# Will this change to a Trainium2 kernel pass its check?

The kernel runs 3 model parts in a row (fnetb, mingru, cerebras) on the 8 cores of one Trainium2 chip. It is written with Tile and Bass and kept as a source tree under src/, which a build step joins into one file. The check builds it, runs it in the instruction-level simulator with the race detector on, and compares the outputs with a reference. The source before the change passes.

## The change

~~~diff
--- a/src/common/banks.py
+++ b/src/common/banks.py
@@ -5,7 +5,7 @@
 COLUMNS = 0
 FLIP = (3, 2)
 MLP, FNETB_OUT, MLP_OUT = (0, 1, 2, 3), (6, 7), (4, 5)
-GATES, GATES_EARLY = (0, 1, 2, 3, 4, 5), (6, 7)
+GATES, GATES_EARLY = (0, 1, 2, 3, 4), (6, 7)
 OUT, OUT_FLIP = (4, 5), (2, 3)
 KEYS = (6, 7, 2, 3)
 CHAIN = (0, 1, 2, 3)
--- a/src/common/consts.py
+++ b/src/common/consts.py
@@ -38,7 +38,13 @@
             nc.vector.memset(table[:], 0.0)
         at = 0
         for name, n, length in columns:
-            nc.scalar.dma_start(out=self.coltab[at : at + n, 0:length], in_=ins[name].rearrange("(n f) -> n f", n=n))
+            if isinstance(n, tuple):
+                spans, n = n, len(n)
+                for i, (first, count) in enumerate(spans):
+                    spot = self.coltab[at + i : at + i + 1, 0:count]
+                    nc.scalar.dma_start(out=spot, in_=ins[name][first : first + count].unsqueeze(0))
+            else:
+                nc.scalar.dma_start(out=self.coltab[at : at + n, 0:length], in_=ins[name].rearrange("(n f) -> n f", n=n))
             self.where[name] = (at, n, length)
             at += n
         assert at <= 128
--- a/src/mingru/config.py
+++ b/src/mingru/config.py
@@ -1,10 +1,11 @@
 from src.common.layer import EIGHT
 D, CH, FF, EPS = 768, 192, 2048, 1e-6
-KD, KF, P, NB = D // 128, FF // 128, 96, 2
+KD, KF = D // 128, FF // 128
+BLOCKS = ((128, 64), (0, 128))
 CHUNKS = 2
 PER = KF // CHUNKS
 SHARDS = {"mingru_w_y": (None, EIGHT), "mingru_w_u": (None, EIGHT), "mingru_w_f": (None, EIGHT), "mingru_b_u": (EIGHT,), "mingru_b_f": (EIGHT,)}
-COLUMNS = [("mingru_b_u", 2, 96), ("mingru_b_f", 2, 96), ("mingru_g_m", 6, 128)]
+COLUMNS = [("mingru_b_u", BLOCKS, 128), ("mingru_b_f", BLOCKS, 128), ("mingru_g_m", 6, 128)]
 LANES = [("mingru_g_a", 6)]
 ROW_PARTS = [[("mingru_b_o", 0, D)]]
 
--- a/src/mingru/flow.py
+++ b/src/mingru/flow.py
@@ -2,9 +2,8 @@
 from src.common.norm import ACT
 from src.common.rows import EARLY
 from src.mingru import gates, mlp
-from src.mingru.config import NB
 def scan(env):
-    gates.bias(env)
+    gates.prepare(env)
     gates.gates(env)
     norm.table(env, ACT.Sqrt)
 def rest(env, between):
--- a/src/mingru/gates.py
+++ b/src/mingru/gates.py
@@ -2,26 +2,31 @@
 from src.common import banks, exchange, pe
 from src.common.pipeline import Pipeline
 from src.common.rows import blocks, places
-from src.mingru.config import KD, NB, P
+from src.mingru.config import BLOCKS, KD
 ALU = mybir.AluOpType
 ACT = mybir.ActivationFunctionType
-def bias(env):
-    env.nc.vector.tensor_scalar(env.arena["m.bf"][:], env.consts.col("mingru_b_f"), 1.5, 0.5, ALU.add, ALU.mult)
-    env.nc.vector.tensor_scalar(env.arena["m.bu"][:], env.consts.col("mingru_b_u"), -1.0, None, ALU.mult)
+def prepare(env):
+    a, nc = env.arena, env.nc
+    nc.vector.tensor_scalar(a["m.bf"][:], env.consts.col("mingru_b_f"), 1.5, 0.5, ALU.add, ALU.mult)
+    nc.vector.tensor_scalar(a["m.bu"][:], env.consts.col("mingru_b_u"), -1.0, None, ALU.mult)
+    first, n = BLOCKS[0]
+    for i, w in enumerate("fy"):
+        nc.vector.tensor_copy(a["m.wfy"][:, :, i, :], a[f"m.w{w}"][:, :, first : first + n])
 class Columns:
     def __init__(self, env, p, i, b, n, shape, before):
         a, slot = env.arena, i % 2
         self.env, self.p, self.i, self.b, self.n, self.shape = env, p, i, b, n, shape
         self.last, self.same = [*before, None, None][:2]
-        self.keep, self.side, self.trail = (a[f"m.{t}{slot}"][:, b, 0:n] for t in ("keep", "side", "trail"))
-        self.feed = a["m.feed"][:, b, 0:n]
+        self.p_ = slice(0, BLOCKS[b][1])
+        self.keep, self.side, self.trail = (a[f"m.{t}{slot}"][self.p_, b, 0:n] for t in ("keep", "side", "trail"))
+        self.feed = a["m.feed"][self.p_, b, 0:n]
     def run(self, who, ins, *marks):
         self.p.wait(who, *marks)
         return self.p.step(who, ins())
     def keep_gate(self, f, product):
-        act, half, b = self.env.nc.scalar.activation, self.env.consts.number[0.5][0:P], self.b
+        act, half, b = self.env.nc.scalar.activation, self.env.consts.number[0.5][self.p_], self.b
         gone = self.same and self.same.scanned
-        bias = self.env.arena["m.bf"][:, b : b + 1]
+        bias = self.env.arena["m.bf"][self.p_, b : b + 1]
         self.f_read = self.run("act", lambda: act(self.keep, f, ACT.Tanh, bias=bias, scale=0.5), product, gone)
         self.kept = self.run("act", lambda: act(self.keep, self.keep, ACT.Identity, bias=half, scale=0.5), self.f_read)
     def side_gate(self, y, product):
@@ -31,48 +36,57 @@
         v, a, b = self.env.nc.vector, self.env.arena, self.b
         feed = lambda: v.scalar_tensor_tensor(self.feed, self.keep, 1.0, u, ALU.subtract, ALU.mult)
         self.u_read = self.run("dve", feed, product, self.kept, self.last and self.last.scanned)
-        first = self.last.trail[:, self.last.n - 1 : self.last.n] if self.last else a["m.bu"][:, b : b + 1]
+        first = self.last.trail[:, self.last.n - 1 : self.last.n] if self.last else a["m.bu"][self.p_, b : b + 1]
         run = lambda: v.tensor_tensor_scan(self.trail, self.keep, self.feed, first, ALU.mult, ALU.subtract)
         self.scanned = self.run("dve", run, self.u_read, self.same and self.same.zed)
-        z, shape, bias = places(a[f"m.z{b}"])[self.i], self.shape, self.env.consts.col("mingru_b_u", b)
+        z, shape, bias = places(a[f"m.z{b}"])[self.i], self.shape, self.env.consts.col("mingru_b_u", b)[self.p_]
         both = lambda: v.scalar_tensor_tensor(z, shape(self.trail), bias, shape(self.side), ALU.add, ALU.mult)
         self.zed = self.run("dve", both, self.scanned, self.y_read)
-NAMES = ("hT", "wy", "wf", "wu", "bf", "bu", "feed", *(f"{t}{i}" for t in ("keep", "side", "trail") for i in range(2)))
-GROUPS = [(b, w) for b in range(NB) for w in ("wf", "wu", "wy")]
-NARROW = {("wf", 0): (0, 0), ("wy", 0): (0, 1), ("wf", 1): (0, 2), ("wy", 1): (0, 3), ("wu", 0): (1, 0), ("wu", 1): (1, 1)}
+NAMES = ("hT", "wy", "wf", "wu", "wfy", "bf", "bu", "feed", *(f"{t}{i}" for t in ("keep", "side", "trail") for i in range(2)))
+GROUPS = [(0, "fy"), (0, "u"), (1, "f"), (1, "u"), (1, "y")]
+NARROW = [(0, 0), (1, 0), (0, 1), (1, 1), (0, 2)]
 def gates(env):
     a = env.arena
-    wide = [a.bank(b, (P, 448)) for b in banks.GATES]
-    narrow = [a.bank(b, (P, 4, 128)) for b in banks.GATES_EARLY]
+    wide = [a.bank(b, (128, 448)) for b in banks.GATES]
+    narrow = [a.bank(b, (128, 4, 128)) for b in banks.GATES_EARLY]
     (n0, shape0, rhs0), (n1, shape1, rhs1), (_, _, rhs2) = blocks(a["m.hT"])
     with Pipeline(env, "gates", [*(a[f"m.{n}"] for n in NAMES), a["k.cols"], a["k.numbers"], *wide]) as p:
         def product(out, g, rhs, start=True):
-            b, w = GROUPS[g]
-            pairs = [(a[f"m.{w}"][:, k, b * P : (b + 1) * P], rhs(k)) for k in range(KD)]
-            return p.step("pe", pe.chain(env, out, pairs, start=start, skip_group_check=True))
-        spots = [NARROW[w, b] for b, w in GROUPS]
-        first = [narrow[i][:, j, :] for i, j in spots]
-        second = [bank[:] for bank in wide]
-        early = [product(shape0(first[g]), g, rhs0, start=spots[g][1] == 0) for g in range(6)]
-        marks = [product(shape1(second[g]), g, rhs1) for g in range(6)]
-        last = [max((m for m, s in zip(early, spots) if s[0] == i), key=lambda m: m.count) for i in range(2)]
-        before = consume(env, p, 0, (n0, shape0), first, [last[i] for i, _ in spots], [()] * NB)
+            (b, w), (first, n) = GROUPS[g], BLOCKS[GROUPS[g][0]]
+            both = w == "fy"
+            weights = lambda k: a["m.wfy"][:, k].rearrange("p i c -> p (i c)") if both else a[f"m.w{w}"][:, k, first : first + n]
+            pairs = [(weights(k), rhs(k)) for k in range(KD)]
+            return p.step("pe", pe.chain(env, out(slice(0, 128 if both else n)), pairs, start=start, skip_group_check=True))
+        spot = lambda g: (lambda rows: shape0(narrow[NARROW[g][0]][rows, NARROW[g][1], :]))
+        second = lambda g: (lambda rows: shape1(wide[g][rows, :]))
+        every = range(len(GROUPS))
+        early = [product(spot(g), g, rhs0, start=NARROW[g][1] == 0) for g in every]
+        marks = [product(second(g), g, rhs1) for g in every]
+        last = [[m for m, (i, _) in zip(early, NARROW) if i == bank][-1] for bank in range(2)]
+        taken = [narrow[i][:, j, :] for i, j in NARROW]
+        before = consume(env, p, 0, (n0, shape0), taken, [last[i] for i, _ in NARROW], [()] * len(BLOCKS))
         for bank, mark in zip(narrow, (before[1][0].y_read, before[1][0].u_read)):
             p.release(bank, mark)
-        before = consume(env, p, 1, (n1, shape1), second, marks, before)
+        taken = [bank[:] for bank in wide]
+        before = consume(env, p, 1, (n1, shape1), taken, marks, before)
         marks = []
         for g, (b, w) in enumerate(GROUPS):
-            p.wait("pe", getattr(before[b][0], f"{w[1]}_read"))
-            marks.append(product(shape1(second[g]), g, rhs2))
-        before = consume(env, p, 2, (n1, shape1), second, marks, before)
-        for b in range(NB):
+            p.wait("pe", getattr(before[b][0], f"{w[-1]}_read"))
+            marks.append(product(second(g), g, rhs2))
+        before = consume(env, p, 2, (n1, shape1), taken, marks, before)
+        for b in range(len(BLOCKS)):
             p.transfer((a[f"m.zall{b}"][:], a[f"m.z{b}"][:]), before[b][0].zed, **exchange.SWAP)
 def consume(env, p, i, columns, inputs, products, before):
     now = []
-    for b in range(NB):
-        one, at = Columns(env, p, i, b, *columns, before[b]), {w: g for g, (c, w) in enumerate(GROUPS) if c == b}
-        for w, gate in (("wf", one.keep_gate), ("wy", one.side_gate), ("wu", one.scan)):
-            gate(inputs[at[w]], products[at[w]])
+    for b, (_, n) in enumerate(BLOCKS):
+        one = Columns(env, p, i, b, *columns, before[b])
+        at = {w: (inputs[g], products[g]) for g, (c, w) in enumerate(GROUPS) if c == b}
+        if "fy" in at:
+            both, product = at["fy"]
+            at.update(f=(both[0:n], product), y=(both[n : 2 * n], product))
+        one.keep_gate(at["f"][0][0:n], at["f"][1])
+        one.side_gate(at["y"][0][0:n], at["y"][1])
+        one.scan(at["u"][0][0:n], at["u"][1])
         now.append((one, *before[b]))
     return now
 
--- a/src/mingru/load.py
+++ b/src/mingru/load.py
@@ -1,8 +1,9 @@
-from src.mingru.config import CHUNKS, FF, P, PER
+from src.mingru.config import BLOCKS, CHUNKS, FF, PER
 def gates(env):
     return [[(env.arena[f"m.w{n}"][:], env.ins[f"mingru_w_{n}"].rearrange("(p k) c -> p k c", p=128))] for n in "yfu"]
 def out(env):
-    return [[(env.arena["m.wo"][:], env.ins["mingru_w_o"].rearrange("(c p) d -> p c d", p=P))]]
+    src = env.ins["mingru_w_o"].rearrange("(r c) d -> c r d", r=8)
+    return [[(env.arena[f"m.wo{b}"][:], src[first : first + n])] for b, (first, n) in enumerate(BLOCKS)]
 def mlp(env, c, parts):
     n, loads = FF // CHUNKS, []
     for w in parts:
--- a/src/mingru/mlp.py
+++ b/src/mingru/mlp.py
@@ -2,19 +2,19 @@
 from src.common import norm, pe
 from src.common.pipeline import Banks, Pipeline
 from src.common.rows import HALVES
-from src.mingru.config import CHUNKS, EPS, KD, NB, PER
+from src.mingru.config import BLOCKS, CHUNKS, EPS, KD, PER
 ALU = mybir.AluOpType
 ACT = mybir.ActivationFunctionType
 def project_out(env, banks, flip_banks):
-    a, nc, wo, x2, hn = env.arena, env.nc, *(env.arena[f"m.{n}"] for n in ("wo", "x2", "hn"))
+    a, nc, x2, hn = env.arena, env.nc, env.arena["m.x2"], env.arena["m.hn"]
     out = [a.bank(b, (128, 384)) for b in banks]
     for n, c in enumerate(HALVES):
         env.consts.add_row(out[n][:], "mingru_b_o", skip=n * 384, start=True)
         nc.tensor.matmul(out[n][:], env.consts.ident[:], a["f.y"][:, c], start=False, stop=False)
-    for b in range(NB):
+    for b in range(len(BLOCKS)):
         for n, c in enumerate(HALVES):
-            pairs = [(a[f"m.zall{b}"][:, r, :], wo[:, NB * r + b, c]) for r in range(8)]
-            pe.chain(env, out[n][:], pairs, start=False, stop=b == NB - 1)
+            pairs = [(a[f"m.zall{b}"][:, r, :], a[f"m.wo{b}"][:, r, c]) for r in range(8)]
+            pe.chain(env, out[n][:], pairs, start=False, stop=b == len(BLOCKS) - 1)
     env.warm(3)
     rstd = norm.rms_scale(env, "m.n1", [o[:] for o in out], [hn[:, c] for c in HALVES], EPS)
     for n, (c, on) in enumerate(zip(HALVES, ("dve", "act"))):
--- a/src/mingru/plan.py
+++ b/src/mingru/plan.py
@@ -1,20 +1,21 @@
 from src.common import norm
 from src.common.arena import BF16, F32, Buf
 from src.common.layer import Layer
-from src.mingru.config import CH, CHUNKS, COLUMNS, D, FF, KD, KF, LANES, NB, P, PER, ROW_PARTS, SHARDS
+from src.mingru.config import BLOCKS, CH, CHUNKS, COLUMNS, D, FF, KD, KF, LANES, PER, ROW_PARTS, SHARDS
 BUFS = [
     *[Buf(f"m.w{n}", (128, KD, CH), BF16) for n in "yfu"],
-    Buf("m.wo", (P, 16, D), BF16),
+    Buf("m.wfy", (128, KD, 2, 64), BF16),
+    *[Buf(f"m.wo{b}", (n, 8, D), BF16) for b, (_, n) in enumerate(BLOCKS)],
     *[Buf(f"m.w{n}{c}", (128, KD, FF // CHUNKS), BF16) for n in ("gate", "up") for c in range(CHUNKS)],
     *[Buf(f"m.wdown{c}", (128, PER, D), BF16) for c in range(CHUNKS)],
-    Buf("m.bf", (P, NB), F32),
-    Buf("m.bu", (P, NB), F32),
+    Buf("m.bf", (128, len(BLOCKS)), F32),
+    Buf("m.bu", (128, len(BLOCKS)), F32),
     Buf("m.hT", (128, 8, D), BF16, pinned="ahead"),
-    Buf("m.feed", (P, NB, 448), F32),
-    *[Buf(f"m.{t}{i}", (P, NB, 448), F32) for t in ("keep", "trail") for i in range(2)],
-    *[Buf(f"m.side{i}", (P, NB, 448), BF16) for i in range(2)],
-    *[Buf(f"m.z{b}", (P, 8, 128), BF16) for b in range(NB)],
-    *[Buf(f"m.zall{b}", (P, 8, 128), BF16, pinned="ahead") for b in range(NB)],
+    Buf("m.feed", (128, len(BLOCKS), 448), F32),
+    *[Buf(f"m.{t}{i}", (128, len(BLOCKS), 448), F32) for t in ("keep", "trail") for i in range(2)],
+    *[Buf(f"m.side{i}", (128, len(BLOCKS), 448), BF16) for i in range(2)],
+    *[Buf(f"m.z{b}", (n, 8, 128), BF16) for b, (_, n) in enumerate(BLOCKS)],
+    *[Buf(f"m.zall{b}", (n, 8, 128), BF16, pinned="ahead") for b, (_, n) in enumerate(BLOCKS)],
     Buf("m.x2", (128, D), F32),
     Buf("m.hn", (128, D), BF16),
     Buf("m.h2T", (128, KD, 128), BF16),
~~~

## Review

The change splits the 192 gate columns of each core into blocks of 64 and 128 and merges f and y weights for the 64 block. How does the present src/mingru/gates.py set its Pipeline, banks and marks?

~~~text
$ cat -n src/mingru/gates.py | sed -n '1,80p'
1	from concourse import mybir
2	from src.common import banks, exchange, pe
3	from src.common.pipeline import Pipeline
4	from src.common.rows import blocks, places
5	from src.mingru.config import KD, NB, P
6	ALU = mybir.AluOpType
7	ACT = mybir.ActivationFunctionType
8	def bias(env):
9	    env.nc.vector.tensor_scalar(env.arena["m.bf"][:], env.consts.col("mingru_b_f"), 1.5, 0.5, ALU.add, ALU.mult)
10	    env.nc.vector.tensor_scalar(env.arena["m.bu"][:], env.consts.col("mingru_b_u"), -1.0, None, ALU.mult)
11	class Columns:
12	    def __init__(self, env, p, i, b, n, shape, before):
13	        a, slot = env.arena, i % 2
14	        self.env, self.p, self.i, self.b, self.n, self.shape = env, p, i, b, n, shape
15	        self.last, self.same = [*before, None, None][:2]
16	        self.keep, self.side, self.trail = (a[f"m.{t}{slot}"][:, b, 0:n] for t in ("keep", "side", "trail"))
17	        self.feed = a["m.feed"][:, b, 0:n]
18	    def run(self, who, ins, *marks):
19	        self.p.wait(who, *marks)
20	        return self.p.step(who, ins())
21	    def keep_gate(self, f, product):
22	        act, half, b = self.env.nc.scalar.activation, self.env.consts.number[0.5][0:P], self.b
23	        gone = self.same and self.same.scanned
24	        bias = self.env.arena["m.bf"][:, b : b + 1]
25	        self.f_read = self.run("act", lambda: act(self.keep, f, ACT.Tanh, bias=bias, scale=0.5), product, gone)
26	        self.kept = self.run("act", lambda: act(self.keep, self.keep, ACT.Identity, bias=half, scale=0.5), self.f_read)
27	    def side_gate(self, y, product):
28	        gone = self.same and self.same.zed
29	        self.y_read = self.run("act", lambda: self.env.nc.scalar.activation(self.side, y, ACT.Silu), product, gone)
30	    def scan(self, u, product):
31	        v, a, b = self.env.nc.vector, self.env.arena, self.b
32	        feed = lambda: v.scalar_tensor_tensor(self.feed, self.keep, 1.0, u, ALU.subtract, ALU.mult)
33	        self.u_read = self.run("dve", feed, product, self.kept, self.last and self.last.scanned)
34	        first = self.last.trail[:, self.last.n - 1 : self.last.n] if self.last else a["m.bu"][:, b : b + 1]
35	        run = lambda: v.tensor_tensor_scan(self.trail, self.keep, self.feed, first, ALU.mult, ALU.subtract)
36	        self.scanned = self.run("dve", run, self.u_read, self.same and self.same.zed)
37	        z, shape, bias = places(a[f"m.z{b}"])[self.i], self.shape, self.env.consts.col("mingru_b_u", b)
38	        both = lambda: v.scalar_tensor_tensor(z, shape(self.trail), bias, shape(self.side), ALU.add, ALU.mult)
39	        self.zed = self.run("dve", both, self.scanned, self.y_read)
40	NAMES = ("hT", "wy", "wf", "wu", "bf", "bu", "feed", *(f"{t}{i}" for t in ("keep", "side", "trail") for i in range(2)))
41	GROUPS = [(b, w) for b in range(NB) for w in ("wf", "wu", "wy")]
42	NARROW = {("wf", 0): (0, 0), ("wy", 0): (0, 1), ("wf", 1): (0, 2), ("wy", 1): (0, 3), ("wu", 0): (1, 0), ("wu", 1): (1, 1)}
43	def gates(env):
44	    a = env.arena
45	    wide = [a.bank(b, (P, 448)) for b in banks.GATES]
46	    narrow = [a.bank(b, (P, 4, 128)) for b in banks.GATES_EARLY]
47	    (n0, shape0, rhs0), (n1, shape1, rhs1), (_, _, rhs2) = blocks(a["m.hT"])
48	    with Pipeline(env, "gates", [*(a[f"m.{n}"] for n in NAMES), a["k.cols"], a["k.numbers"], *wide]) as p:
49	        def product(out, g, rhs, start=True):
50	            b, w = GROUPS[g]
51	            pairs = [(a[f"m.{w}"][:, k, b * P : (b + 1) * P], rhs(k)) for k in range(KD)]
52	            return p.step("pe", pe.chain(env, out, pairs, start=start, skip_group_check=True))
53	        spots = [NARROW[w, b] for b, w in GROUPS]
54	        first = [narrow[i][:, j, :] for i, j in spots]
55	        second = [bank[:] for bank in wide]
56	        early = [product(shape0(first[g]), g, rhs0, start=spots[g][1] == 0) for g in range(6)]
57	        marks = [product(shape1(second[g]), g, rhs1) for g in range(6)]
58	        last = [max((m for m, s in zip(early, spots) if s[0] == i), key=lambda m: m.count) for i in range(2)]
59	        before = consume(env, p, 0, (n0, shape0), first, [last[i] for i, _ in spots], [()] * NB)
60	        for bank, mark in zip(narrow, (before[1][0].y_read, before[1][0].u_read)):
61	            p.release(bank, mark)
62	        before = consume(env, p, 1, (n1, shape1), second, marks, before)
63	        marks = []
64	        for g, (b, w) in enumerate(GROUPS):
65	            p.wait("pe", getattr(before[b][0], f"{w[1]}_read"))
66	            marks.append(product(shape1(second[g]), g, rhs2))
67	        before = consume(env, p, 2, (n1, shape1), second, marks, before)
68	        for b in range(NB):
69	            p.transfer((a[f"m.zall{b}"][:], a[f"m.z{b}"][:]), before[b][0].zed, **exchange.SWAP)
70	def consume(env, p, i, columns, inputs, products, before):
71	    now = []
72	    for b in range(NB):
73	        one, at = Columns(env, p, i, b, *columns, before[b]), {w: g for g, (c, w) in enumerate(GROUPS) if c == b}
74	        for w, gate in (("wf", one.keep_gate), ("wy", one.side_gate), ("wu", one.scan)):
75	            gate(inputs[at[w]], products[at[w]])
76	        now.append((one, *before[b]))
77	    return now
~~~

The lines show start=True on only the first spot of each narrow bank. After the change, spot (1, 0) is the 64-row product u of block 0, and u of block 1 covers 128 rows with start=False, so rows 64 to 127 are a question. Other hazards are padding in coltab, the new copy into m.wfy, and 64-row transfers. How does src/common/consts.py fill and transpose the column table?

~~~text
$ cat -n src/common/consts.py | sed -n '1,80p'
1	from concourse import bass, mybir
2	from concourse.masks import make_identity
3	from src.common.arena import BF16, F32, Buf
4	ALU = mybir.AluOpType
5	def bufs(rows, lanes):
6	    return [
7	        Buf("k.ident", (128, 128), BF16),
8	        Buf("k.half", (128, 64), BF16),
9	        Buf("k.own", (128, 16), BF16),
10	        Buf("k.fold", (128, 16), BF16),
11	        Buf("k.numbers", (128, 4), F32),
12	        Buf("k.spare", (1, 1), F32),
13	        Buf("k.mark", (1, 1), BF16),
14	        Buf("k.lane", (128, 4), F32),
15	        Buf("k.coltab", (128, 128), BF16),
16	        *[Buf(f"k.lanes{i}", (128, lanes), dtype) for i, dtype in enumerate((BF16, F32))],
17	        Buf("k.cols", (128, 128), F32),
18	        *[Buf(f"k.rows{i}", (n, 768), BF16) for i, n in enumerate(rows)],
19	        *[Buf(f"k.pick{i}", (n, n, 128), BF16) for i, n in enumerate(rows)],
20	    ]
21	class Consts:
22	    def __init__(self, env, columns, lanes, rows):
23	        self.env, arena = env, env.arena
24	        self.ident, self.half, self.own, self.fold = (arena[f"k.{n}"] for n in ("ident", "half", "own", "fold"))
25	        self.coltab, self.cols = arena["k.coltab"], arena["k.cols"]
26	        self.rows, self.pick = ([arena[f"k.{n}{i}"] for i in range(len(rows))] for n in ("rows", "pick"))
27	        self.number = {x: arena["k.numbers"][:, i : i + 1] for i, x in enumerate((0.5, 0.25, 1e-6, 1e-5))}
28	        self.lane = arena["k.lane"]
29	        self.where, self.row_of = {}, {}
30	        make_identity(env.nc, self.ident[:])
31	        self.lanes = [arena[f"k.lanes{i}"] for i in range(2)]
32	        self.load(columns, lanes, rows)
33	        self.matrices()
34	    def load(self, columns, lanes, rows):
35	        nc, ins = self.env.nc, self.env.ins
36	        nc.vector.memset(self.coltab[:], 0.0)
37	        for table in self.rows:
38	            nc.vector.memset(table[:], 0.0)
39	        at = 0
40	        for name, n, length in columns:
41	            nc.scalar.dma_start(out=self.coltab[at : at + n, 0:length], in_=ins[name].rearrange("(n f) -> n f", n=n))
42	            self.where[name] = (at, n, length)
43	            at += n
44	        assert at <= 128
45	        at = 0
46	        for name, n in lanes:
47	            nc.scalar.dma_start(out=self.lanes[0][:, at : at + n], in_=ins[name].rearrange("(p k) -> p k", p=128))
48	            self.where[name] = (at, n)
49	            at += n
50	        for i, layer in enumerate(rows):
51	            for r, parts in enumerate(layer):
52	                c = 0
53	                for name, first, length in parts:
54	                    nc.gpsimd.dma_start(out=self.rows[i][r : r + 1, c : c + length], in_=ins[name][first : first + length].unsqueeze(0))
55	                    self.row_of[name, first] = (i, r, c)
56	                    c += length
57	    def matrices(self):
58	        nc, ident = self.env.nc, self.ident
59	        for x, col in self.number.items():
60	            nc.vector.memset(col, x)
61	        for pick in self.pick:
62	            nc.gpsimd.memset(pick[:], 0.0)
63	            nc.gpsimd.affine_select(
64	                out=pick[:], in_=pick[:], compare_op=ALU.not_equal, fill=1.0, base=0,
65	                pattern=[[-1, pick.shape[1]], [0, 128]], channel_multiplier=1,
66	            )
67	        pid = self.env.index(nc.vector)
68	        nc.vector.tensor_copy(self.half[:], ident[:, bass.ds(pid % 2 * 64, 64)])
69	        own = ident[:].rearrange("p (h s i) -> p h s i", h=2, s=8)[:, :, bass.ds(pid, 1), :]
70	        nc.vector.tensor_copy(self.own[:].rearrange("p (h s i) -> p h s i", h=2, s=1), own)
71	        for w in range(4):
72	            nc.vector.reduce_sum(self.lane[:, w : w + 1], ident[:, w::4], axis=mybir.AxisListType.X)
73	        nc.vector.tensor_copy(self.fold[:], ident[:, 0:16])
74	        for r in range(1, 8):
75	            nc.vector.tensor_add(self.fold[:], self.fold[:], ident[:, 16 * r : 16 * r + 16])
76	    def flip_columns(self, bank):
77	        self.env.nc.tensor.transpose(bank[:], self.coltab[:], self.ident[:])
78	        self.env.nc.vector.tensor_copy(self.cols[:], bank[:])
79	        self.env.nc.vector.tensor_copy(self.lanes[1][:], self.lanes[0][:])
80	    def keep(self):
~~~

Where do the docs speak of the start flag, and does any line say whether it acts on a whole bank or on the written rows?

~~~text
$ grep -rnE 'start=|\bstart\b.*(bank|accum|flag|zero)|pending.zero|has_written|accumulat.*start' docs
(library or docs, not printed)
~~~

In consts.py line 36 writes zeros over coltab before the loads, so padding is written. The docs grep answered the start question: it pointed to lines 105 to 168 of the PSUM page, where a start clears the written bank only for the 32-row quadrants touched. What does that page say the simulator does with a bit left set?

~~~text
$ cat -n docs/trainium-docs/memories/02-psum.md | sed -n '155,175p'
(library or docs, not printed)
~~~

The same finding makes the history of bank 7 decisive, because its bits of rows 64 to 127 stay as the previous user left them. Where over the whole of src/ are banks allocated or named?

~~~text
$ grep -rnE 'banks\.|\.bank\(' src
src/schedule.py:20:    env.fill = fill = Fill(lambda us: pe.keep_warm(env, banks.WARM, us))
src/schedule.py:21:    ring = Ring(a, banks.KEYS)
src/common/arena.py:64:        return self.arena.bank(self.banks[(self.turn - 1) % len(self.banks)], shape, dtype)
src/common/pe.py:40:        out, ident = env.arena.bank(bank, (128, 4, 128)), env.consts.ident
src/fnetb/mix.py:20:    acc = [a.bank(b, (128, 2, 128)) for b in banks]
src/fnetb/mix.py:29:    out = [a.bank(b, (128, 384)) for b in banks]
src/fnetb/flow.py:7:    mix.tables(env, banks.MIX_TABLES)
src/fnetb/flow.py:8:    mix.first_product(env, banks.MIX_FIRST)
src/fnetb/flow.py:9:    env.consts.flip_columns(a.bank(banks.COLUMNS, (128, 128), env.consts.coltab.dtype))
src/fnetb/flow.py:10:    y = mix.second_product(env, banks.MIX_SECOND)
src/fnetb/flow.py:11:    mix.row_params(env, banks.MIX_ROWS)
src/fnetb/flow.py:12:    norms.first(env, y, banks.FLIP)
src/fnetb/flow.py:14:    y = mlp.mlp(env, banks.MLP, banks.FNETB_OUT)
src/fnetb/flow.py:17:    norms.second(env, y, banks.FLIP)
src/fnetb/mlp.py:9:    out = [a.bank(b, (128, 384)) for b in banks]
src/fnetb/mlp.py:13:        chunk(env, c, [a.bank(b, (128, 128)) for b in ring], out)
src/mingru/gates.py:45:    wide = [a.bank(b, (P, 448)) for b in banks.GATES]
src/mingru/gates.py:46:    narrow = [a.bank(b, (P, 4, 128)) for b in banks.GATES_EARLY]
src/mingru/flow.py:11:    mlp.project_out(env, banks.OUT, banks.OUT_FLIP)
src/mingru/flow.py:14:    mlp.mlp(env, banks.MLP, banks.MLP_OUT)
src/mingru/mlp.py:10:    out = [a.bank(b, (128, 384)) for b in banks]
src/mingru/mlp.py:27:    out = [a.bank(b, (128, 384)) for b in banks]
src/mingru/mlp.py:28:    tiles = [a.bank(b, (128, 4, 128)) for b in ring]
src/mingru/mlp.py:52:            banks.append((slot, bank))
src/cerebras/flow.py:6:    chain, up_flip = banks.CHAIN, banks.UP_FLIP
src/cerebras/flow.py:36:    products = dense.begin_up(env, banks.UP)
src/cerebras/dense.py:10:        bank = env.arena.bank(banks[n], (16, 512))
src/cerebras/dense.py:40:        out.append(a.bank(banks[n], (128, 384)))
src/cerebras/dense.py:64:    out = [a.bank(bank, (128, 512)) for bank in banks[:3]]
src/cerebras/attend.py:74:    out, mixed = [a.bank(b, (NB, 512)) for b in banks.SCORES], [a.bank(b, (NB, HD)) for b in banks.MIXES]
src/cerebras/attend.py:75:    score, weights = [bank[:, 0:HD] for bank in out], [a.bank(b, (128, RUN, NB), BF16) for b in banks.WEIGHTS]
src/cerebras/qkv.py:17:    for bank, n in zip(banks.QKV, "qkv"):
src/cerebras/qkv.py:18:        out[n] = a.bank(bank, (NB, NH, HD))
src/cerebras/qkv.py:20:    for bank, ks in zip(banks.QKV_FLIP, LANES):
src/cerebras/qkv.py:21:        flipped.append(a.bank(bank, (128, len(ks), NB)))
src/cerebras/qkv.py:40:    flip = pe.flip(env, Ring(a, banks.QKV_FLIP[0:1]), [q[:, h, :] for h in range(NH)], rows=NB)
~~~

What does src/common/banks.py list for the banks 6 and 7?

~~~text
$ cat -n src/common/banks.py | sed -n '1,40p'
1	MIX_TABLES = (6, 7)
2	MIX_FIRST = (0, 1, 2, 3, 4, 5)
3	MIX_SECOND = (6, 7)
4	MIX_ROWS = (1, 2)
5	COLUMNS = 0
6	FLIP = (3, 2)
7	MLP, FNETB_OUT, MLP_OUT = (0, 1, 2, 3), (6, 7), (4, 5)
8	GATES, GATES_EARLY = (0, 1, 2, 3, 4, 5), (6, 7)
9	OUT, OUT_FLIP = (4, 5), (2, 3)
10	KEYS = (6, 7, 2, 3)
11	CHAIN = (0, 1, 2, 3)
12	QKV, QKV_FLIP, UP_FLIP, UP = (1, 2, 3), (0, 4, 5), (2, 3, 6), (4, 5)
13	SCORES, WEIGHTS, MIXES = (4, 5, 0), (6, 7), (1, 2, 3)
14	WARM = 1
~~~

The diff keeps pe.chain as the emitter of each product. Does src/common/pe.py put start on the first matmul of a chain alone?

~~~text
$ cat -n src/common/pe.py | sed -n '1,60p'
1	from concourse import mybir
2	from src.common.arena import BF16, Ring
3	ACT = mybir.ActivationFunctionType
4	ALU = mybir.AluOpType
5	def chain(env, out, pairs, start=True, stop=True, **kw):
6	    pairs = list(pairs)
7	    for i, (lhsT, rhs) in enumerate(pairs):
8	        last = env.nc.tensor.matmul(out, lhsT, rhs, start=start and i == 0, stop=stop and i == len(pairs) - 1, **kw)
9	    return last
10	def flip(env, ring, blocks, rows=128):
11	    n = blocks[0].free_size()
12	    bank = ring.take((128, len(blocks), rows), BF16)
13	    for i, b in enumerate(blocks):
14	        env.nc.tensor.transpose(bank[0:n, i, :], b, env.consts.ident[0:rows, 0:rows])
15	    return bank
16	def scaled(env, out, in_, scale, bias=None, on="act"):
17	    nc = env.nc
18	    if on == "act":
19	        return nc.scalar.activation(out, in_, ACT.Identity, bias=0.0 if bias is None else bias, scale=scale)
20	    if bias is None:
21	        return nc.vector.tensor_scalar_mul(out, in_, scale)
22	    return nc.vector.tensor_scalar(out, in_, scale, bias, ALU.mult, ALU.add)
23	def flip_scaled(env, banks, x, out, gain, bias=None, lanes=False):
24	    col, rows, n = env.consts.col, x.shape[0], x.free_size() // 128
25	    split = n - n // (2 if bias else 3)
26	    blocks = [x[:, k::n] if lanes else x[:, k * 128 : (k + 1) * 128] for k in range(n)]
27	    parts = zip(banks, (blocks[:split], blocks[split:]))
28	    first, second = [flip(env, Ring(env.arena, (bank,)), some, rows) for bank, some in parts]
29	    if bias:
30	        for k in range(split):
31	            scaled(env, out[:, k, :], first[:, k, :], col(gain, k), col(bias, k), "dve")
32	    else:
33	        gains = col(gain)[:, 0:split].unsqueeze(2).to_broadcast([128, split, rows])
34	        env.nc.vector.tensor_mul(out[:, 0:split, :], first[:], gains)
35	    for k in range(split, n):
36	        scaled(env, out[:, k, :], second[:, k - split, :], col(gain, k), col(bias, k) if bias else None)
37	def keep_warm(env, bank, us):
38	    n = int(us * 0.7 / 0.22)
39	    if n > 0:
40	        out, ident = env.arena.bank(bank, (128, 4, 128)), env.consts.ident
41	        for _ in range(n):
42	            env.nc.tensor.matmul(out[:], ident[:], ident[:].unsqueeze(1).to_broadcast([128, 4, 128]), start=True, stop=True)
~~~

pe.chain starts only its first matmul. Bank 7 is also named by the key ring, the fnetb output, the weight banks and mix tables. By the PSUM page, a start=False matmul accumulates onto elements whose bit is set, and the simulator raises where such an addition would meet bytes that a different tensor last wrote. A transpose may clear bits, so order matters. In what order does src/schedule.py emit the users of banks 6 and 7?

~~~text
$ cat -n src/schedule.py | sed -n '1,80p'
1	from src.cerebras import attend, flow as cerebras, keys, load as c_load
2	from src.common import banks, norm, pe
3	from src.common.arena import Ring
4	from src.common.fill import Fill
5	from src.common.norm import ACT
6	from src.common.stream import SMALL
7	from src.fnetb import flow as fnetb, load as f_load
8	from src.mingru import flow as mingru, load as m_load
9	from src.outputs import Rows
10	def begin(env):
11	    env.stream.flow(4)
12	    env.stream.run(f_load.inputs(env))
13	    env.stream.flow()
14	    f_load.own_rows(env)
15	def run(env):
16	    with env.tc.manual_schedule():
17	        stages(env)
18	def stages(env):
19	    a, stream = env.arena, env.stream
20	    env.fill = fill = Fill(lambda us: pe.keep_warm(env, banks.WARM, us))
21	    ring = Ring(a, banks.KEYS)
22	    stream.run(f_load.weights(env))
23	    stream.flow(8, SMALL)
24	    stream.run(m_load.gates(env))
25	    env.warm(8)
26	    stream.run(m_load.out(env))
27	    fnetb.run(env)
28	    fnetb.hand_over(env)
29	    env.warm(11)
30	    stream.flow(8)
31	    stream.run(m_load.mlp(env, 0, ("gate",)) + c_load.keys(env, 0) + c_load.keys(env, 1))
32	    stream.flow(6, SMALL)
33	    stream.run(m_load.mlp(env, 0, ("up",)))
34	    stream.flow(8, SMALL)
35	    stream.run(m_load.mlp(env, 1, ("gate", "up")))
36	    stream.flow(8)
37	    stream.run(m_load.mlp(env, 0, ("down",)) + m_load.mlp(env, 1, ("down",)))
38	    for h in range(3):
39	        fill.add(keys.flip(env, h, ring))
40	    mingru.scan(env)
41	    outputs = [Rows(env, 0, "f.y"), Rows(env, 1, "m.y")]
42	    outputs[0].collect()
43	    fill(11.5)
44	    env.warm(1)
45	    def between():
46	        stream.seen(a["m.h2T"][:])
47	        attend.clear_mask(env)
48	        stream.run(c_load.keys(env, 2))
49	        stream.flow(6, SMALL)
50	        stream.run(c_load.qkv(env))
51	    mingru.rest(env, between)
52	    norm.table(env, ACT.Sqrt)
53	    fill(12)
54	    env.warm(3)
55	    cerebras.chain(env, outputs)
56	    for name in ("f.y", "m.y"):
57	        a.touch(name)
~~~

In the schedule, mingru.scan follows fnetb.run and fnetb.hand_over. The grep shows src/fnetb/flow.py calling mlp.mlp with FNETB_OUT, which is banks 6 and 7, and the fnetb output banks have 384 float columns in src/fnetb/mlp.py line 9. Which matmuls write them, over which columns, and with which start flags?

~~~text
$ cat -n src/fnetb/mlp.py | sed -n '1,50p'
1	from concourse import mybir
2	from src.common import pe
3	from src.common.pipeline import Banks, Pipeline
4	from src.common.rows import HALVES
5	from src.fnetb.config import CHUNKS, DOWN, KD, KF, PER
6	ACT = mybir.ActivationFunctionType
7	def mlp(env, ring, banks):
8	    a = env.arena
9	    out = [a.bank(b, (128, 384)) for b in banks]
10	    for n, c in enumerate(HALVES):
11	        env.consts.add_row(out[n][:], "fnetb_b_m0down", skip=n * 384, start=True)
12	    for c in range(CHUNKS):
13	        chunk(env, c, [a.bank(b, (128, 128)) for b in ring], out)
14	    return [o[:] for o in out]
15	def chunk(env, c, tiles, out):
16	    a, nc = env.arena, env.nc
17	    up, hidT, cols = (a[n] for n in (f"f.wup{c}", "f.hidT", "k.cols"))
18	    parts = [(a[f"f.wdown{i}"], first, end) for i, (first, end) in enumerate(DOWN) if c * PER <= first < (c + 1) * PER]
19	    xT, ident = a["f.xT"], env.consts.ident
20	    with Pipeline(env, f"f_mlp{c}", [up, *(w for w, _, _ in parts), xT, hidT, cols, *[ident] * (c == 0), *tiles, *out]) as p:
21	        ring, marks = Banks(p, tiles), []
22	        for i in range(PER):
23	            f, (slot, bank) = c * PER + i, ring.take()
24	            product = p.step("pe", pe.chain(env, bank[:], [(up[:, k, i * 128 : (i + 1) * 128], xT[:, k, :]) for k in range(KD)]))
25	            p.wait("act", product)
26	            bias = env.consts.col("fnetb_b_m0up", f)
27	            marks.append(p.step("act", nc.scalar.activation(hidT[:, f, :], bank[:], ACT.Gelu_apprx_tanh, bias=bias)))
28	            ring.read_by(slot, marks[-1])
29	        for k in range(KD if c == 0 else 0):
30	            spot = out[2 * k // KD][:, k % (KD // 2) * 128 : (k % (KD // 2) + 1) * 128]
31	            nc.tensor.matmul(spot, xT[:, k, :], ident[:], start=False, stop=False)
32	        for f, down, first in [(f, w, first) for w, first, end in parts for f in range(first, end)]:
33	            p.wait("pe", marks[f - c * PER])
34	            for n, half in enumerate(HALVES):
35	                last = nc.tensor.matmul(out[n][:], hidT[:, f, :], down[:, f - first, half], start=False, stop=f == KF - 1)
36	        p.step("pe", last)
~~~

Bank tensors come from the arena. Does src/common/arena.py place each bank request as a new tensor at a full bank?

~~~text
$ cat -n src/common/arena.py | sed -n '1,80p'
1	from dataclasses import dataclass
2	from random import Random
3	from concourse import mybir
4	BF16 = mybir.dt.bfloat16
5	F32 = mybir.dt.float32
6	LIMIT = 212800
7	BANK = 2048
8	RESTS = (400, 250, 150, 100, 60, 30, 10, 0)
9	@dataclass(frozen=True)
10	class Buf:
11	    name: str
12	    shape: tuple
13	    dtype: object
14	    pinned: str = ""
15	def row_bytes(buf):
16	    n = 4 if buf.dtype is F32 else 2
17	    for d in buf.shape[1:]:
18	        n *= d
19	    return (n + 31) // 32 * 32
20	def first_fit(bufs, spans):
21	    placed, offsets = [], {}
22	    for b in bufs:
23	        (lo, hi), n, spot = spans[b.name], row_bytes(b), 0
24	        for start, end, first, last in sorted(placed):
25	            if first <= hi and lo <= last and start < spot + n and spot < end:
26	                spot = end
27	        placed.append((spot, spot + n, lo, hi))
28	        offsets[b.name] = spot
29	    return max(end for _, end, _, _ in placed), offsets
30	def pack(bufs, spans):
31	    dice, best = Random(1), None
32	    for rest in RESTS:
33	        long = {name: (first, last + rest) for name, (first, last) in spans.items()}
34	        weight = {b.name: row_bytes(b) * (spans[b.name][1] - spans[b.name][0] + 1) for b in bufs}
35	        for turn in range(60):
36	            order = sorted(bufs, key=lambda b: -weight[b.name] * (1 if turn == 0 else dice.uniform(0.3, 1)))
37	            top, offsets = first_fit(order, long)
38	            best = min(best or top, top)
39	            if top <= LIMIT:
40	                return offsets
41	    raise AssertionError(f"the plan needs {best} bytes, {LIMIT} are there")
42	class Arena:
43	    def __init__(self, nc, psum, base, plan, spans):
44	        self.nc, self.psum, self.base, self.plan = nc, psum, base, plan
45	        self.offsets = pack([plan[name] for name in spans], spans)
46	        self.made, self.count = {}, 0
47	    def __getitem__(self, name):
48	        if name not in self.made:
49	            b = self.plan[name]
50	            self.made[name] = self.nc.alloc_sbuf_tensor_at(name.replace(".", "_"), list(b.shape), b.dtype, offset=self.base + self.offsets[name])
51	        return self.made[name]
52	    def touch(self, name):
53	        assert name in self.made, name
54	    def sent(self, dst, src):
55	        pass
56	    def bank(self, i, shape, dtype=F32):
57	        self.count += 1
58	        return self.psum.tile(list(shape), dtype, name=f"bank{i}_{self.count}", offset=i * BANK)
59	class Ring:
60	    def __init__(self, arena, banks):
61	        self.arena, self.banks, self.turn = arena, tuple(banks), 0
62	    def take(self, shape, dtype=F32):
63	        self.turn += 1
64	        return self.arena.bank(self.banks[(self.turn - 1) % len(self.banks)], shape, dtype)
~~~

The queue of fill jobs decides whether a transpose reaches bank 7 before the gates. Does src/common/fill.py run a job when it is added, or only when called?

~~~text
$ cat -n src/common/fill.py | sed -n '1,50p'
1	class Fill:
2	    def __init__(self, idle):
3	        self.queue, self.idle = [], idle
4	    def add(self, *stages):
5	        self.queue.extend(stages)
6	    def __call__(self, us):
7	        while us > 0 and self.queue:
8	            try:
9	                us -= next(self.queue[0])
10	            except StopIteration:
11	                self.queue.pop(0)
12	    def drain(self):
13	        self(float("inf"))
~~~

Fill jobs run only when called, in schedule.py first at line 43, after mingru.scan. fnetb/flow.py calls norms.second with the flip banks 3 and 2 after the matmuls into banks 6 and 7. Does src/fnetb/norms.py make the tensor engine write again into banks 6 or 7?

~~~text
$ cat -n src/fnetb/norms.py | sed -n '1,60p'
1	from concourse import mybir
2	from src.common import norm, pe
3	from src.common.rows import HALVES
4	from src.fnetb.config import EPS
5	ALU = mybir.AluOpType
6	def first(env, y, banks):
7	    a, nc = env.arena, env.nc
8	    r, xhat = a["f.r"], a["f.xhat"]
9	    for n, c in enumerate(HALVES):
10	        nc.vector.tensor_add(r[:, c], y[n], a["f.xown"][:, c])
11	    mean, rstd = norm.mean_rstd(env, "f.n1", [r[:, c] for c in HALVES], EPS)
12	    nc.vector.tensor_scalar(xhat[:], r[:], mean, rstd, ALU.subtract, ALU.mult)
13	    pe.flip_scaled(env, banks, xhat[:], a["f.xT"], "fnetb_g_a0", "fnetb_b_a0")
14	def second(env, r2, banks):
15	    a, nc, gb = env.arena, env.nc, env.arena["f.gb"]
16	    t, y0, hn = (a[f"f.{n}"] for n in ("t", "y", "hn"))
17	    mean, rstd = norm.mean_rstd(env, "f.n2", r2, EPS)
18	    for n, c in enumerate(HALVES):
19	        nc.vector.scalar_tensor_tensor(t[:, c], r2[n], mean, gb[:, 0, c], ALU.subtract, ALU.mult)
20	    nc.vector.scalar_tensor_tensor(y0[:], t[:], rstd, gb[:, 1, :], ALU.mult, ALU.add)
21	    rstd = norm.rms_scale(env, "f.n3", [y0[:]], [t[:]], EPS)
22	    nc.vector.tensor_scalar_mul(hn[:], y0[:], rstd)
23	    pe.flip_scaled(env, banks, hn[:], a["f.hT"], "mingru_g_a", lanes=True)
~~~

Each bank request takes a new name in arena.py line 58. Does the changed kernel raise when u of block 1 meets the set bits in bank 7?

## Verdict

1. The change gives block 0 64 rows and puts its u product at spot (1, 0), bank 7. Start is true on that first matmul alone (pe.py line 8). Before, both u products had 96 rows, so that start covered every row the second one wrote.
2. PSUM page line 166: start clears a bank only for the 32-row quadrants written. Now rows 64 to 127 of bank 7 stay uncleared. u of block 1 writes 128 rows at float columns 128 to 255 with start=False.
3. Earlier, fnetb/mlp.py lines 9 to 11 and 35 wrote bank 7 as a (128, 384) tensor, setting bits on those columns. norms.py line 23 uses banks 3 and 2, env.warm bank 1, and the key flips wait in Fill until schedule.py line 43, after the gates. No line read clears the bits between.
4. Line 170: adding onto bytes that a different tensor last wrote raises; arena.py line 58 makes a new tensor. The raise comes before wrong numbers.
5. Column padding is closed: consts.py line 36 zeroes coltab. Bank 6 is closed: its first product fy has 128 rows. Bank releases are closed: y and u of block 1 are read last by act and dve.
6. Open, weighed lower: SBUF room for m.wfy, its copy's ordering, the 64-row shift on the scalar engine, and the 64-row transfer.

Forecast: bad read.

## The check

~~~text
tile_stack_fnetb_mingru_cerebras.py: 38 modules, 1439 lines
E   concourse.bass_interp.WorkerFailure: Worker process crashed during simulation: 1 (exit code 1), 2 (exit code 1), 6 (exit code 1), 7 (exit code 1)
E   Worker 1 raised RuntimeError: Attempt to read data for psum tensor bank7_45_1321 (id: 45) accessed memory that's potentially conflicting with
E     - bank7_22_725 (debug: Some(OpDebugInfo(OpDebugInfoData { op_name: None, tensorizer_id: None, filename: Some("tile_stack_fnetb_mingru_cerebras.py"), lineno: Some(95), bass_funcname: Some("common_arena__Arena.bank"), kernel_name: Some("test_tile_stack_fnetb_mingru_cerebras:timed_kernel"), 
E    [len(self.mem_ids) = 116]
E   caused by RuntimeError: in instruction I-1349: OpDebugInfo(OpDebugInfoData { op_name: None, tensorizer_id: None, filename: Some("tile_stack_fnetb_mingru_cerebras.py"), lineno: Some(769), bass_funcname: Some("common_pe__chain"), kernel_name: Some("test_tile_stack_fnetb_mingru_cerebras:timed_kernel"), 
E   (The other workers' errors are in this exception's `raised`, and on stderr.)
1 failed
~~~

## Finding the cause

The run answered yes: worker 1 raised on bank7_45_1321 against bank7_22_725 in a matmul of pe.chain, as the forecast had it. Each early product is one finished chain, and PSUM page line 129 says a start clears bits and leaves data. Is a start on every early chain enough for the changed kernel to pass?

A matmul of pe.chain would add onto bytes of bank7_45_1321 last written through bank7_22_725, an earlier bank 7 tensor, likely the fnetb output of fnetb/mlp.py line 9, whose matmuls set bits on 384 columns. In the changed gates.py, NARROW puts u of block 0 at (1, 0) and u of block 1 at (1, 1), and early sets start only where the second index is 0. BLOCKS gives block 0 64 rows, so that start clears the quadrants of rows 0 to 63 alone. u of block 1 follows with start=False on 128 rows, and in rows 64 to 127 its bits are still set. With 96 rows in both, the first start covered the second product. A start on each early chain clears its own rows; earlier chains are complete and keep their data.

~~~diff
--- a/src/mingru/gates.py
+++ b/src/mingru/gates.py
@@ -60,7 +60,7 @@
         spot = lambda g: (lambda rows: shape0(narrow[NARROW[g][0]][rows, NARROW[g][1], :]))
         second = lambda g: (lambda rows: shape1(wide[g][rows, :]))
         every = range(len(GROUPS))
-        early = [product(spot(g), g, rhs0, start=NARROW[g][1] == 0) for g in every]
+        early = [product(spot(g), g, rhs0) for g in every]
         marks = [product(second(g), g, rhs1) for g in every]
         last = [[m for m, (i, _) in zip(early, NARROW) if i == bank][-1] for bank in range(2)]
         taken = [narrow[i][:, j, :] for i, j in NARROW]
~~~

The conflict on bank 7 should disappear, because each early chain overwrites its own columns on its first matmul. The kernel likely passes; what remains open is the 64-row shift on the scalar engine, the 64-row transfer and the SBUF ordering of m.wfy.

~~~text
tile_stack_fnetb_mingru_cerebras.py: 38 modules, 1439 lines
Relative error of output 0 in the simulator: 3.515e-03
Relative error of output 1 in the simulator: 5.828e-03
Relative error of output 2 in the simulator: 7.009e-03
1 passed
~~~

## Why

The change gave block 0 64 rows, and in src/mingru/gates.py its u product was the only early product in bank 7 with a start. By 02-psum.md, a start in the simulator clears a bank's bits only on the 32-partition quadrants that the output touches. Rows 64 to 127 stayed uncleared when u of block 1 followed on 128 rows with start=False. The run raised "potentially conflicting with", naming bank7_45_1321 and bank7_22_725; that the latter is the output tensor of src/fnetb/mlp.py is likely, not printed. With a start on every early chain, in banks 6 and 7 alike, the check passed.

Carry away: here bank 7 held when a start of that phase covered each u product's rows, and failed when the second product reached rows that none had covered.

Read before the verdict: src/mingru/gates.py:1-80, src/common/consts.py:1-80, docs/trainium-docs/memories/02-psum.md:155-175, src/common/banks.py:1-40, src/common/pe.py:1-60, src/schedule.py:1-80, src/fnetb/mlp.py:1-50, src/common/arena.py:1-80, src/common/fill.py:1-50, src/fnetb/norms.py:1-60.
